# Will this change to a Trainium2 kernel pass its check?

The kernel runs 3 model parts in a row (whispe, codegen350, persimmon) on the 8 cores of one Trainium2 chip. It is written with Tile and Bass and kept as a source tree under src/, which a build step joins into one file. The check builds it, runs it in the instruction-level simulator with the race detector on, and compares the outputs with a reference. The source before the change passes.

## The change

~~~diff
--- a/src/common/attention.py
+++ b/src/common/attention.py
@@ -12,12 +12,13 @@
         return min(2 * b + 2, self.keys // 128) if self.causal else self.keys // 128
     def first(self, b, k):
         return max(0, 128 * k - 256 * b) if self.causal else 0
-def score_half(K, A, r, b, T):
-    S, m = K.sem, K.mem
+def score_half(K, A, r, b, T, banks=None):
+    S, m, banks = K.sem, K.mem, banks or A.score_banks
     q0 = 256 * b + 128 * T
     top = q0 + 128 if A.causal else A.keys
-    out = [m.bank(A.score_banks[h], 2 if A.keys > 512 else 1) for h in range(2)]
-    K.pe.wait_ge(S.mx, 4 * r + 2 * T)
+    out = [m.bank(banks[h], 2 if A.keys > 512 else 1) for h in range(2)]
+    if banks == A.score_banks:
+        K.pe.wait_ge(S.mx, 4 * r + 2 * T)
     spans = [(k, min(top, k + 512)) for k in range(0, top, 512)]
     for k0, k1 in spans:
         for h in range(2):
@@ -29,8 +30,8 @@
         for h in range(2):
             K.pe.matmul(out[h][:, q0:top], lhsT=m.ident[:], rhs=m.mask_qk[:], start=False, stop=True).then_inc(S.sc, 1)
     K.dve.wait_ge(S.sc, 4 * r + 2 * T + 2)
-    n = A.score_banks[1] - A.score_banks[0]
-    both = m.bank(A.score_banks[0], 2 * n).rearrange("q (h k) -> q h k", h=2)[:, :, 0:top]
+    n = banks[1] - banks[0]
+    both = m.bank(banks[0], 2 * n).rearrange("q (h k) -> q h k", h=2)[:, :, 0:top]
     K.dve.tensor_reduce(out=m.mcol[:, r % 2, T::2], in_=both, axis=AX.X, op=ALU.max, negate=True).then_inc(S.mx, 2)
 def maxima_row(K, A, r, b):
     S, m, n = K.sem, K.mem, A.piece0[r]
@@ -51,6 +52,7 @@
     if n >= 2:
         K.pe.wait_ge(S.ex, n - 1)
     diagonal = A.causal and 128 * k >= 256 * b
+    K.pe.matmul(bank[:, 0:256], lhsT=m.ident[:], rhs=m.qn[:, 0:256], start=True, stop=True)
     for h in range(2):
         at = 256 * h + f
         ins = K.pe.matmul(bank[:, at : 256 * h + 256], lhsT=m.ka[:, h, 128 * k : 128 * k + 128], rhs=m.qa[:, h, 256 * b + f : 256 * b + 256], start=True, stop=not diagonal)
--- a/src/common/vectors.py
+++ b/src/common/vectors.py
@@ -1,16 +1,14 @@
 from src.common.kit import BF, rows_of
 def quad_tables(K):
     S, m = K.sem, K.mem
-    K.pe.wait_ge(S.qe, 9)
     for a in range(4):
-        K.pe.matmul(m.bank(4 + a)[:, 0:256], lhsT=m.spread[rows_of(a)][0:4], rhs=m.vecq[rows_of(a)][0:4], start=True, stop=True).then_inc(S.tp4, 1)
+        K.pe.matmul(m.bank(a)[:, 0:256], lhsT=m.spread[rows_of(a)][0:4], rhs=m.vecq[rows_of(a)][0:4], start=True, stop=True).then_inc(S.tp4, 1)
     for a in (0, 2):
         K.act.wait_ge(S.tp4, a + 2)
-        K.act.copy(out=m.tableq[:, a : a + 2, :], in_=m.bank(4 + a, 2).rearrange("p (a c) -> p a c", a=2)[:, :, 0:256]).then_inc(S.tq4, 1)
+        K.act.copy(out=m.tableq[:, a : a + 2, :], in_=m.bank(a, 2).rearrange("p (a c) -> p a c", a=2)[:, :, 0:256]).then_inc(S.tq4, 1)
 def later_vectors(K):
     S, m = K.sem, K.mem
     out = m.bank(7).bitcast(BF)
-    K.pe.wait_ge(S.tq4, 2)
     for v in range(4):
         part = m.vecb[:, v:256:2] if v < 2 else m.vecb[:, 128 * (v - 2) : 128 * (v - 1)]
         ins = K.pe.transpose(out[:, 32 * v : 32 * v + 24], part, m.ident[0:24, 0:24])
--- a/src/schedule.py
+++ b/src/schedule.py
@@ -25,7 +25,9 @@
 def whispe_heads(K):
     A = first.HEADS
     K.act.preload_act_table_set("exp_and_others")
-    consts.warm(K, 44, 6)
+    vectors.quad_tables(K)
+    consts.warm(K, 36, 6)
+    K.pe.wait_ge(K.sem.tq4, 2)
     stats(K, 0)
     for i in (0, 1):
         norm_in.normalize(K, i)
@@ -50,15 +52,15 @@
     keep(K, 2)
     exchange.hello(K)
     tables.widen(K)
-    vectors.quad_tables(K)
     K.pe.wait_ge(K.sem.hev, 20)
     K.pe.wait_ge(K.sem.hevv, 4)
-    for T in range(2):
-        attention.score_half(K, A, 0, 0, T)
-        K.pe.wait_ge(K.sem.tq4, 2)
-        consts.warm(K, (12, 20)[T], 6)
+    K.pe.wait_ge(K.sem.qe, 8)
+    attention.score_half(K, A, 0, 0, 0)
+    K.pe.wait_ge(K.sem.qe, 9)
+    consts.warm(K, 8, 4)
+    attention.score_half(K, A, 0, 0, 1, banks=(4, 6))
+    attention.maxima_row(K, A, 0, 0)
     vectors.later_vectors(K)
-    attention.maxima_row(K, A, 0, 0)
     tables.turn(K)
     K.pe.wait_ge(K.sem.aug, 12)
 def stats(K, b):
@@ -69,21 +71,23 @@
         qkv.keep(K, b, x)
 def whispe_rounds(K):
     A = first.HEADS
+    ahead = {(0, 0): (1, 0), (0, 3): (1, 1), (0, 5): (2, 0), (1, 2): (2, 1)}
     for b in range(3):
         for k in range(6):
             attention.piece(K, A, b, b, k)
             if k:
                 attention.values(K, A, b, b, k - 1)
-            if b < 2 and k in (1, 3):
-                attention.score_half(K, A, b + 1, b + 1, k // 2)
+            if (b, k) in ahead:
+                r, T = ahead[b, k]
+                attention.score_half(K, A, r, r, T)
             if b == 2 and k == 0:
                 quadnorm.combine(K, 0)
                 oproj.finish(K, 0)
-            if b == 2 and k == 2:
+            if b == 2 and k == 3:
                 quadnorm.turn(K, 0, 0)
-            if b and k == 3:
+            if b and k == 4:
                 oproj.turn(K, b - 1)
-            if b and k == 4:
+            if b and k == 5:
                 oproj.project(K, b - 1)
         if b < 2:
             attention.maxima_row(K, A, b + 1, b + 1)
@@ -92,6 +96,7 @@
             exchange.wait_hello(K)
         oproj.deal_mix(K, b)
     quadnorm.combine(K, 1)
+    consts.warm(K, 16, 0)
 def whispe_ffn(K):
     for m in range(4):
         ffn1.up(K, 0, m)
@@ -111,26 +116,22 @@
         if m == 1:
             quadnorm.turn(K, 2, 2)
     ffn1.down_first(K, 1)
+    pieces1(K, 1)
+    deal1(K, 1)
     out1.add(K, 0)
     norm2.read(K, 0)
-    pieces1(K, 1)
-    deal1(K, 1)
-    quadnorm.combine(K, 3)
-    norm2.finish(K, 0)
     for m in range(4):
         ffn1.up(K, 2, m)
         if m == 1:
-            quadnorm.turn(K, 3, 0)
+            quadnorm.combine(K, 3)
+            norm2.finish(K, 0)
+    ffn1.down_first(K, 2)
+    quadnorm.turn(K, 3, 0)
     out1.add(K, 1)
     norm2.read(K, 1)
-    ffn1.down_first(K, 2)
+    pieces1(K, 2)
     quadnorm.combine(K, 4)
     norm2.finish(K, 1)
-    pieces1(K, 2)
-    quadnorm.turn(K, 4, 1)
-    deal1(K, 2)
-    out1.send(K, 0)
-    out1.send(K, 1)
 def pieces1(K, b):
     for n, T in ffn1.PIECES:
         ffn1.down(K, b, n, T)
@@ -140,6 +141,10 @@
 def codegen(K):
     A = second.HEADS
     heads2(K, 0)
+    quadnorm.turn(K, 4, 1)
+    deal1(K, 2)
+    out1.send(K, 0)
+    out1.send(K, 1)
     ffn2.up(K, 0, 0)
     ffn2.gelu(K, 0, 0)
     heads2(K, 1)
~~~

## Review

The change touches attention.py, vectors.py and schedule.py. What order does src/schedule.py give to the stages of whispe_heads before the change?

~~~text
$ cat -n src/schedule.py | sed -n '1,80p'
1	from src.codegen350 import config as second
2	from src.codegen350 import ffn as ffn2
3	from src.codegen350 import loads as loads2
4	from src.codegen350 import norm as norm2
5	from src.codegen350 import out as out2
6	from src.codegen350 import qkv as qkv2
7	from src.codegen350 import tables
8	from src.common import attention, consts, exchange, quadnorm, stream, vectors
9	from src.common.exchange import SENT, SHARED
10	from src.persimmon import config as third
11	from src.persimmon import ffn as ffn3
12	from src.persimmon import loads as loads3
13	from src.persimmon import norm as norm3
14	from src.persimmon import out as out3
15	from src.whispe import config as first
16	from src.whispe import ffn as ffn1
17	from src.whispe import loads as loads1
18	from src.whispe import norm_in, oproj, qkv
19	from src.whispe import out as out1
20	def prelude(K):
21	    consts.vectors(K)
22	    consts.units(K)
23	    consts.masks(K)
24	    consts.first_columns(K)
25	def whispe_heads(K):
26	    A = first.HEADS
27	    K.act.preload_act_table_set("exp_and_others")
28	    consts.warm(K, 44, 6)
29	    stats(K, 0)
30	    for i in (0, 1):
31	        norm_in.normalize(K, i)
32	        norm_in.turn(K, i)
33	    consts.warm(K, 12, 6)
34	    stats(K, 1)
35	    norm_in.gain(K, 0)
36	    for i in (2, 3):
37	        norm_in.normalize(K, i)
38	        norm_in.turn(K, i)
39	    stats(K, 2)
40	    qkv.project(K, 0)
41	    norm_in.gain(K, 1)
42	    keep(K, 0)
43	    for i in (4, 5):
44	        norm_in.normalize(K, i)
45	        norm_in.turn(K, i)
46	    qkv.project(K, 1)
47	    norm_in.gain(K, 2)
48	    keep(K, 1)
49	    qkv.project(K, 2)
50	    keep(K, 2)
51	    exchange.hello(K)
52	    tables.widen(K)
53	    vectors.quad_tables(K)
54	    K.pe.wait_ge(K.sem.hev, 20)
55	    K.pe.wait_ge(K.sem.hevv, 4)
56	    for T in range(2):
57	        attention.score_half(K, A, 0, 0, T)
58	        K.pe.wait_ge(K.sem.tq4, 2)
59	        consts.warm(K, (12, 20)[T], 6)
60	    vectors.later_vectors(K)
61	    attention.maxima_row(K, A, 0, 0)
62	    tables.turn(K)
63	    K.pe.wait_ge(K.sem.aug, 12)
64	def stats(K, b):
65	    for i in (2 * b, 2 * b + 1):
66	        norm_in.stats(K, i)
67	def keep(K, b):
68	    for x in range(3):
69	        qkv.keep(K, b, x)
70	def whispe_rounds(K):
71	    A = first.HEADS
72	    for b in range(3):
73	        for k in range(6):
74	            attention.piece(K, A, b, b, k)
75	            if k:
76	                attention.values(K, A, b, b, k - 1)
77	            if b < 2 and k in (1, 3):
78	                attention.score_half(K, A, b + 1, b + 1, k // 2)
79	            if b == 2 and k == 0:
80	                quadnorm.combine(K, 0)
~~~

quad_tables at line 53 came after the qkv stages, and the change moves it to the very front, next to preload_act_table_set. Which banks, waits and increments does src/common/attention.py use in score_half, maxima_row, piece and values?

~~~text
$ cat -n src/common/attention.py | sed -n '1,80p'
1	from dataclasses import dataclass
2	from src.common.kit import ACT, ALU, AX, BF, block, heads
3	SCALE = 0.125
4	@dataclass(frozen=True)
5	class Attention:
6	    keys: int
7	    causal: bool
8	    piece0: dict
9	    score_banks: tuple
10	    mix_bank: int
11	    def chunks(self, b):
12	        return min(2 * b + 2, self.keys // 128) if self.causal else self.keys // 128
13	    def first(self, b, k):
14	        return max(0, 128 * k - 256 * b) if self.causal else 0
15	def score_half(K, A, r, b, T):
16	    S, m = K.sem, K.mem
17	    q0 = 256 * b + 128 * T
18	    top = q0 + 128 if A.causal else A.keys
19	    out = [m.bank(A.score_banks[h], 2 if A.keys > 512 else 1) for h in range(2)]
20	    K.pe.wait_ge(S.mx, 4 * r + 2 * T)
21	    spans = [(k, min(top, k + 512)) for k in range(0, top, 512)]
22	    for k0, k1 in spans:
23	        for h in range(2):
24	            last = not A.causal and k1 == top
25	            ins = K.pe.matmul(out[h][:, k0:k1], lhsT=m.qn[heads(h), q0 : q0 + 128], rhs=m.kn[heads(h), k0:k1], start=True, stop=not A.causal or k1 < top)
26	            if last:
27	                ins.then_inc(S.sc, 1)
28	    if A.causal:
29	        for h in range(2):
30	            K.pe.matmul(out[h][:, q0:top], lhsT=m.ident[:], rhs=m.mask_qk[:], start=False, stop=True).then_inc(S.sc, 1)
31	    K.dve.wait_ge(S.sc, 4 * r + 2 * T + 2)
32	    n = A.score_banks[1] - A.score_banks[0]
33	    both = m.bank(A.score_banks[0], 2 * n).rearrange("q (h k) -> q h k", h=2)[:, :, 0:top]
34	    K.dve.tensor_reduce(out=m.mcol[:, r % 2, T::2], in_=both, axis=AX.X, op=ALU.max, negate=True).then_inc(S.mx, 2)
35	def maxima_row(K, A, r, b):
36	    S, m, n = K.sem, K.mem, A.piece0[r]
37	    out = m.bank(4 + n % 2).bitcast(BF)[64:65, 0:512]
38	    K.pe.wait_ge(S.mx, 4 * r + 4)
39	    if n >= 2:
40	        K.pe.wait_ge(S.ex, n - 1)
41	    for i in range(4):
42	        ins = K.pe.transpose(out[:, 128 * i : 128 * i + 128], m.mcol[:, r % 2, i : i + 1], m.ident[:])
43	    ins.then_inc(S.mr, 1)
44	    K.act.wait_ge(S.mr, r + 1)
45	    K.act.copy(out=m.qa[64:65, :, block(b)], in_=out.rearrange("o (h q) -> o h q", h=2)).then_inc(S.mq, 1)
46	def piece(K, A, r, b, k):
47	    S, m, n, f = K.sem, K.mem, A.piece0[r] + k, A.first(b, k)
48	    bank = m.bank(4 + n % 2)
49	    if k == 0:
50	        K.pe.wait_ge(S.mq, r + 1)
51	    if n >= 2:
52	        K.pe.wait_ge(S.ex, n - 1)
53	    diagonal = A.causal and 128 * k >= 256 * b
54	    for h in range(2):
55	        at = 256 * h + f
56	        ins = K.pe.matmul(bank[:, at : 256 * h + 256], lhsT=m.ka[:, h, 128 * k : 128 * k + 128], rhs=m.qa[:, h, 256 * b + f : 256 * b + 256], start=True, stop=not diagonal)
57	        if diagonal:
58	            ins = K.pe.matmul(bank[:, at : at + 128], lhsT=m.ident[:], rhs=m.mask_kq[:], start=False, stop=True)
59	    ins.then_inc(S.s2, 1)
60	    K.act.wait_ge(S.s2, n + 1)
61	    if n >= 4:
62	        K.act.wait_ge(S.av, n - 3)
63	    both = bank.rearrange("k (h q) -> k h q", h=2)
64	    K.act.activation(out=m.pT[:, n % 4, :, f:256], in_=both[:, :, f:256], func=ACT.Exp, scale=SCALE).then_inc(S.ex, 1)
65	def values(K, A, r, b, k):
66	    S, m, n = K.sem, K.mem, A.piece0[r] + k
67	    bank = m.bank(A.mix_bank)
68	    K.pe.wait_ge(S.ex, n + 1)
69	    if k == 0 and r:
70	        K.pe.wait_ge(S.mix, r)
71	        if r == 4:
72	            K.pe.wait_ge(S.mg, 4)
73	    for T in range(2):
74	        if A.causal and 128 * k >= 256 * b + 128 * (T + 1):
75	            continue
76	        for h in range(2):
77	            ins = K.pe.matmul(
78	                bank[:, 65 * (2 * T + h) : 65 * (2 * T + h) + 65], lhsT=m.pT[:, n % 4, h, 128 * T : 128 * T + 128], rhs=m.v[:, k, h, :],
79	                start=(k, T, h) == (0, 0, 0), stop=k == A.chunks(b) - 1, skip_group_check=True,
80	            )
~~~

score_half waits on mx only for its own banks; piece gets a matmul over all rows of qn columns 0 to 255, for every round that calls it. Open hazards so far: qn read against later writers, bank 4 to 7 sharing. The change puts bank 0 to 3 under quad_tables, bank 4 to 7 under the second score half, and reorders the early users. Which lines of src/ take a PSUM bank?

~~~text
$ grep -rnE '\.bank\(|score_banks|mix_bank|def bank' src
src/common/arena.py:63:    def bank(self, i, n=1):
src/common/consts.py:54:    out = K.mem.bank(7).bitcast(BF)
src/common/consts.py:61:        K.pe.matmul(K.mem.bank(bank)[:, 0:128], lhsT=K.mem.ident[:], rhs=K.mem.ident[:], start=True, stop=True)
src/common/vectors.py:6:        K.pe.matmul(m.bank(4 + a)[:, 0:256], lhsT=m.spread[rows_of(a)][0:4], rhs=m.vecq[rows_of(a)][0:4], start=True, stop=True).then_inc(S.tp4, 1)
src/common/vectors.py:9:        K.act.copy(out=m.tableq[:, a : a + 2, :], in_=m.bank(4 + a, 2).rearrange("p (a c) -> p a c", a=2)[:, :, 0:256]).then_inc(S.tq4, 1)
src/common/vectors.py:12:    out = m.bank(7).bitcast(BF)
src/common/fold.py:4:    S, m, out = K.sem, K.mem, K.mem.bank(6)[:, 0:256]
src/common/fold.py:19:    K.dve.tensor_tensor(out=m.y[:, f, :], in0=m.bank(6)[:, 0:256], in1=residual, op=ALU.add).then_inc(S.yq, 1)
src/common/quadnorm.py:5:    return K.mem.bank(7 if q < 3 else 6)
src/common/attention.py:9:    score_banks: tuple
src/common/attention.py:10:    mix_bank: int
src/common/attention.py:19:    out = [m.bank(A.score_banks[h], 2 if A.keys > 512 else 1) for h in range(2)]
src/common/attention.py:32:    n = A.score_banks[1] - A.score_banks[0]
src/common/attention.py:33:    both = m.bank(A.score_banks[0], 2 * n).rearrange("q (h k) -> q h k", h=2)[:, :, 0:top]
src/common/attention.py:37:    out = m.bank(4 + n % 2).bitcast(BF)[64:65, 0:512]
src/common/attention.py:48:    bank = m.bank(4 + n % 2)
src/common/attention.py:67:    bank = m.bank(A.mix_bank)
src/common/attention.py:84:    rows = m.bank(A.mix_bank)[:, 0:260].rearrange("q (g c) -> q g c", g=4)
src/common/ffn.py:4:    return K.mem.bank(t % 4 // 2)[:, 256 * (t % 2) : 256 * (t % 2) + 256]
src/common/ffn.py:22:            K.mem.bank(2 + d % 4), lhsT=l[:, 128 * T : 128 * T + 128], rhs=r[:, 512 * n : 512 * n + 512],
src/common/ffn.py:33:    (K.act.copy if T == 0 else K.dve.tensor_copy)(out=dst, in_=K.mem.bank(2 + d % 4)).then_inc((S.ea, S.ev)[T], 1)
src/whispe/config.py:4:HEADS = Attention(keys=768, causal=False, piece0={0: 0, 1: 6, 2: 12}, score_banks=(0, 2), mix_bank=6)
src/whispe/norm_in.py:23:    return K.mem.bank(2 * (b % 2), 2).bitcast(BF).rearrange("p (c t) -> p c t", c=8)
src/whispe/qkv.py:5:def bank_qk(K, b):
src/whispe/qkv.py:6:    return K.mem.bank(4 + b % 2)
src/whispe/qkv.py:7:def bank_v(K, b):
src/whispe/qkv.py:8:    return K.mem.bank(6 + b % 2)[:, 0:256]
src/whispe/oproj.py:14:    out = m.bank(7).bitcast(BF)[:, 640:896]
src/whispe/oproj.py:26:    S, m, out = K.sem, K.mem, K.mem.bank(7)[:, 0:256]
src/persimmon/out.py:8:    S, m, out = K.sem, K.mem, K.mem.bank(6 + n % 2)[:, 0:128]
src/codegen350/config.py:6:HEADS = Attention(keys=512, causal=True, piece0={3: 18, 4: 22}, score_banks=(2, 3), mix_bank=7)
src/codegen350/tables.py:15:    out = m.bank(7).bitcast(BF)
src/codegen350/ffn.py:22:    out = m.bank(HEADS.mix_bank).bitcast(BF)[:, 640:896]
src/codegen350/qkv.py:15:    outs = (m.bank(2)[:, 0:256], m.bank(2)[:, 256:512], m.bank(3)[:, 0:256])
src/codegen350/qkv.py:29:        K.act.copy(out=m.turn_q[:, x, :], in_=m.bank(2)[:, 256 * x : 256 * x + 256]).then_inc(S.rq, 1)
src/codegen350/qkv.py:31:    K.act.copy(out=m.turn_v[:], in_=m.bank(3)[:, 0:256]).then_inc(S.vt, 1)
src/codegen350/qkv.py:43:        K.pe.matmul(m.bank(4 + x)[:, 0:256], lhsT=m.swap[:], rhs=m.turn_q[:, x, :], start=True, stop=True).then_inc(S.sw, 1)
src/codegen350/qkv.py:47:        K.dve.tensor_tensor(out=m.turn_1[:, x, :], in0=m.bank(4 + x)[:, 0:256], in1=m.sin[:, block(b)], op=ALU.mult).then_inc(S.r1, 1)
src/codegen350/qkv.py:58:    out = m.bank(3).bitcast(BF)[:, 512:768]
~~~

quad_tables reads spread and vecq on PE, and in the old order qe 9 stood before that read. Which waits or increments in src/common/consts.py order the vecq load and the spread copy before a PE read?

~~~text
$ cat -n src/common/consts.py | sed -n '1,70p'
1	from src.common.kit import ALU, AX, BF, F32, row, rows_of
2	def units(K):
3	    nc, m = K.nc, K.mem
4	    nc.gpsimd.memset(m.ident[:], 1.0)
5	    nc.gpsimd.affine_select(out=m.ident[:], in_=m.ident[:], pattern=[[-1, 128]], compare_op=ALU.is_equal, fill=0.0, base=0, channel_multiplier=1)
6	    nc.vector.memset(m.ones[:], 1.0)
7	    nc.vector.memset(m.half[:], -0.5)
8	    nc.vector.memset(m.sel[:], 0.0)
9	    nc.vector.tensor_reduce(out=m.s16[:], in_=m.ident[:].rearrange("k (r p) -> k p r", r=8), axis=AX.X, op=ALU.add)
10	    for T in range(2):
11	        nc.vector.tensor_copy(out=m.sel[:, T, 16 * T : 16 * T + 16], in_=m.s16[:])
12	    nc.vector.tensor_reduce(out=m.s32[:], in_=m.ident[:].rearrange("k (j t) -> k t j", j=4), axis=AX.X, op=ALU.add)
13	    for j in range(4):
14	        nc.vector.tensor_scalar(out=m.quad[:, j, :], in0=m.s32[:], scalar1=0.25, scalar2=None, op0=ALU.mult)
15	def masks(K):
16	    nc, m = K.nc, K.mem
17	    for mask, sign in ((m.mask_qk, 1), (m.mask_kq, -1)):
18	        nc.gpsimd.memset(mask[:], 0.0)
19	        nc.gpsimd.affine_select(out=mask[:], in_=mask[:], pattern=[[-sign, 128]], compare_op=ALU.is_ge, fill=-1e30, base=0, channel_multiplier=sign)
20	    pairs, unit = (t[:].rearrange("k (i e) -> k i e", e=2) for t in (m.swap, m.ident))
21	    nc.vector.tensor_scalar(out=pairs[:, :, 0], in0=unit[:, :, 1], scalar1=-1.0, scalar2=None, op0=ALU.mult)
22	    nc.vector.tensor_copy(out=pairs[:, :, 1], in_=unit[:, :, 0])
23	    for t, eng in ((m.ka, nc.gpsimd), (m.qa, nc.vector)):
24	        eng.memset(t[64:128].rearrange("p h t -> p (h t)").bitcast(F32), 0.0)
25	    nc.gpsimd.memset(m.ka[64:65, :, :], 1.0)
26	    nc.gpsimd.memset(m.v[:, :, :, 64:65], 1.0)
27	    for a in range(4):
28	        rows = rows_of(a)
29	        unit = m.ident[rows, 32 * a : 32 * a + 4][0:4].unsqueeze(2).broadcast_to([4, 4, 32])
30	        nc.gpsimd.tensor_copy(out=m.spread[rows][0:4].rearrange("p (j t) -> p j t", j=4), in_=unit)
31	def vectors(K):
32	    nc, m, ins = K.nc, K.mem, K.ins
33	    w = lambda n: ins["whispe_" + n]
34	    load = lambda dst, src: nc.scalar.dma_start(out=dst, in_=src)
35	    for at, n in ((0, "g_a"), (4, "b_a")):
36	        load(m.veca[at : at + 4, :], w(n).rearrange("(j c) -> j c", j=4))
37	    load(m.veca[8:9, 0:128], row(w("b_q")))
38	    load(m.veca[8:9, 128:256], row(w("b_k")))
39	    load(m.bv1[:], row(w("b_v")))
40	    for a, n in enumerate(("whispe_g_m", "whispe_b_m", "codegen350_g_a", "codegen350_b_a")):
41	        load(m.vecq[rows_of(a)][0:4], ins[n].rearrange("(j c) -> j c", j=4))
42	    at = 0
43	    for n in ("whispe_b_up", "codegen350_b_up", "persimmon_b_up", "persimmon_g_m", "persimmon_b_m"):
44	        src = ins[n].rearrange("(r c) -> r c", c=256)
45	        load(m.vecb[at : at + src.shape[0]], src)
46	        at += src.shape[0]
47	    for t, n in ((m.rcos, "cos"), (m.rsin, "sin")):
48	        load(t[:], ins["codegen350_" + n].rearrange("(i p) f -> p i f", p=128))
49	    load(m.bo1[:], row(w("b_o")))
50	    load(m.bd12[0:1], row(w("b_down")))
51	    load(m.bd12[32:33], row(ins["codegen350_b_down"]))
52	def first_columns(K):
53	    nc, m = K.nc, K.mem
54	    out = K.mem.bank(7).bitcast(BF)
55	    for v in range(4):
56	        part = m.veca[:, v:256:2] if v < 2 else m.veca[:, 128 * (v - 2) : 128 * (v - 1)]
57	        nc.tensor.transpose(out[:, 32 * v : 32 * v + 9], part, m.ident[0:9, 0:9])
58	    nc.vector.tensor_copy(out=m.cola[:], in_=out[:, 0:128].rearrange("p (v r) -> p v r", v=4)[:, :, 0:9])
59	def warm(K, n, bank):
60	    for _ in range(n):
61	        K.pe.matmul(K.mem.bank(bank)[:, 0:128], lhsT=K.mem.ident[:], rhs=K.mem.ident[:], start=True, stop=True)
~~~

The lines of consts.py carry no semaphore: vectors, units and masks use nc directly, so an outer frame must order them. Where does src/schedule.py call prelude and whispe_heads, and what stands between them?

~~~text
$ cat -n src/schedule.py | sed -n '232,262p'
232	def weights(K):
233	    stream.stream(K, 0, loads1.first_loads(K))
234	    stream.stream(K, first.load("wo0"), loads1.loads(K))
235	    stream.stream(K, second.load("wq"), loads2.loads(K))
236	    stream.stream(K, third.load("wu0"), loads3.loads(K))
237	def layers(K):
238	    S, m = K.sem, K.mem
239	    prelude(K)
240	    done = {(S.got0, 1): [K.y0[:, :]], (S.got1, 1): [K.y1[:, :]], **{(S.got2[n], 1): [K.y2[n][:, :]] for n in range(4)}, (S.fin, 2): [*(t[:] for t in m.placed), m.psum[:]]}
241	    with K.tc.tile_critical(name="layers", done=done):
242	        weights(K)
243	        whispe_heads(K)
244	        whispe_rounds(K)
245	        whispe_ffn(K)
246	        codegen(K)
247	        persimmon(K)
248	        finish(K)
249	    K.sp.dma_start(out=K.outs[0][:, :], in_=K.y0[:, :])
250	    K.sp.dma_start(out=K.outs[1][:, :], in_=K.y1[:, :])
251	    for n in range(4):
252	        K.sp.dma_start(out=K.outs[2][:, 512 * n : 512 * n + 512], in_=K.y2[n][:, :])
~~~

The critical opens at schedule.py line 241 after the prelude at line 239. Moved quad_tables frees banks 0 to 3 early, and stats and norm_in.turn follow. In src/whispe/norm_in.py which banks, waits and counts do turn and gain use, and on which engines?

~~~text
$ cat -n src/whispe/norm_in.py | sed -n '1,60p'
1	from src.common.kit import ACT, ALU, BF, EPS, block
2	from src.common.stream import landed
3	from src.whispe.config import load
4	def stats(K, i):
5	    S, m = K.sem, K.mem
6	    st, mv, rstd = m.stat1[:, i], m.mv1[:, i, :], m.rstd1[:, i : i + 1]
7	    K.dve.wait_ge(*landed(K, load(f"x{i}")))
8	    for g in range(2):
9	        ins = K.dve.bn_stats(out=st[:, g, :], in_=m.x[:, i, 512 * g : 512 * g + 512])
10	    ins.then_inc(S.dv, 1)
11	    K.dve.wait_ge(S.dv, 2 * i + 1)
12	    K.dve.bn_aggr(out=mv, in_=st.rearrange("p g s -> p (g s)")).then_inc(S.dv, 1)
13	    K.dve.wait_ge(S.dv, 2 * i + 2)
14	    K.dve.tensor_scalar(out=rstd, in0=mv[:, 1:2], scalar1=EPS, scalar2=None, op0=ALU.add).then_inc(S.st, 1)
15	    K.pool.wait_ge(S.st, i + 1)
16	    K.pool.tensor_tensor(out=rstd, in0=rstd, in1=m.half[:], op=ALU.pow).then_inc(S.pw1, 1)
17	def normalize(K, i):
18	    S, m = K.sem, K.mem
19	    K.dve.wait_ge(S.pw1, i + 1)
20	    x = m.x[:, i, :]
21	    K.dve.tensor_scalar(out=x, in0=x, scalar1=m.mv1[:, i, 0:1], scalar2=m.rstd1[:, i : i + 1], op0=ALU.subtract, op1=ALU.mult).then_inc(S.nrm, 1)
22	def turned(K, b):
23	    return K.mem.bank(2 * (b % 2), 2).bitcast(BF).rearrange("p (c t) -> p c t", c=8)
24	def turn(K, i):
25	    S, m, b = K.sem, K.mem, i // 2
26	    K.pe.wait_ge(S.nrm, i + 1)
27	    if b == 2 and i % 2 == 0:
28	        K.pe.wait_ge(S.hev, 8)
29	    for c in range(8):
30	        j, u = divmod(c, 2)
31	        at = 128 * (i % 2)
32	        ins = K.pe.transpose(turned(K, b)[:, c, at : at + 128], m.x[:, i, 256 * j + u : 256 * (j + 1) : 2], m.ident[:])
33	    ins.then_inc(S.tr, 1)
34	def gain(K, b):
35	    S, m = K.sem, K.mem
36	    engines = (K.act,) if b < 2 else (K.act, K.dve)
37	    for eng in engines:
38	        eng.wait_ge(S.tr, 2 * b + 2)
39	    for c in range(8):
40	        j, u = divmod(c, 2)
41	        g, bias = m.cola[:, u, j : j + 1], m.cola[:, u, 4 + j : 5 + j]
42	        out, src = m.h1[:, c, block(b)], turned(K, b)[:, c, :]
43	        if b == 2 and c >= 4:
44	            K.dve.tensor_scalar(out=out, in0=src, scalar1=g, scalar2=bias, op0=ALU.mult, op1=ALU.add).then_inc(S.hevv, 1)
45	        else:
46	            K.act.activation(out=out, in_=src, func=ACT.Identity, scale=g, bias=bias).then_inc(S.hev, 1)
47	def wait_chunk(K, b, c):
48	    if b < 2:
49	        K.pe.wait_ge(K.sem.hev, 8 * b + c + 1)
50	    elif c >= 4:
51	        K.pe.wait_ge(K.sem.hevv, c - 3)
52	    else:
53	        K.pe.wait_ge(K.sem.hev, 16 + c + 1)
~~~

Open hazards: qe 8 against the banks 4 to 7 that keep reads. In src/whispe/qkv.py which banks, waits and increments do project and keep carry?

~~~text
$ cat -n src/whispe/qkv.py | sed -n '1,60p'
1	from src.common.kit import ACT, block, halves_first, heads
2	from src.common.stream import landed
3	from src.whispe.config import load
4	from src.whispe.norm_in import wait_chunk
5	def bank_qk(K, b):
6	    return K.mem.bank(4 + b % 2)
7	def bank_v(K, b):
8	    return K.mem.bank(6 + b % 2)[:, 0:256]
9	def project(K, b):
10	    S, m, o = K.sem, K.mem, bank_qk(K, b)
11	    if b == 2:
12	        K.pe.wait_ge(S.qe, 3)
13	    for x, (w, name) in enumerate(((m.wq1, "wq"), (m.wk1, "wk"))):
14	        K.pe.wait_ge(*landed(K, load(name)))
15	        for c in range(8):
16	            if x == 0:
17	                wait_chunk(K, b, c)
18	            ins = K.pe.matmul(o[:, 256 * x : 256 * x + 256], lhsT=w[:, c, :], rhs=m.h1[:, c, block(b)], start=c == 0, stop=c == 7)
19	        ins.then_inc(S.q, 1)
20	    K.pe.wait_ge(*landed(K, load("wv")))
21	    for T in range(2):
22	        out, at = bank_v(K, b)[:, 128 * T : 128 * T + 128], 256 * b + 128 * T
23	        K.pe.matmul(out, lhsT=m.ones[0:1, 0:128], rhs=m.bv1[:], start=True, stop=False)
24	        for c in range(8):
25	            ins = K.pe.matmul(out, lhsT=m.h1[:, c, at : at + 128], rhs=m.wv1[:, c, :], start=False, stop=c == 7)
26	    ins.then_inc(S.q, 1)
27	def keep(K, b, x):
28	    S, m = K.sem, K.mem
29	    K.act.wait_ge(S.q, 3 * b + max(x + 1, 2))
30	    if x == 2:
31	        K.act.copy(out=m.v[:, 2 * b : 2 * b + 2, :, 0:64], in_=bank_v(K, b).rearrange("p (T h c) -> p T h c", T=2, h=2)).then_inc(S.qe, 1)
32	        return
33	    dst, apart = ((m.qn, m.qa), (m.kn, m.ka))[x]
34	    bias = m.cola[:, 2 + x, 8:9]
35	    out = dst[:, block(b)]
36	    src = bank_qk(K, b)[:, 256 * x : 256 * x + 256]
37	    if x == 0:
38	        out, src = halves_first(out), src.rearrange("q (s T p) -> q s T p", s=8, T=2)
39	    K.act.activation(out=out, in_=src, func=ACT.Identity, bias=bias).then_inc(S.qe, 1)
40	    if b == 0:
41	        K.pool.wait_ge(S.pw1, 6)
42	    K.pool.wait_ge(S.qe, 3 * b + x + 1)
43	    for h in range(2):
44	        K.pool.tensor_copy(out=apart[0:64, h, block(b)], in_=dst[heads(h), block(b)]).then_inc(S.aug, 1)
~~~

The lines show qe 1 to 9 on Activation alone: with qe 8 qn and kn are whole, and with qe 9 banks 4 to 7 are read out. The new matmul in piece reads qn columns 0 to 255 in each round. Which waits in src/codegen350/qkv.py hold a later write of qn back?

~~~text
$ cat -n src/codegen350/qkv.py | sed -n '1,75p'
1	from src.codegen350.config import AUG0, CHUNKS, Q0, load
2	from src.common import quadnorm
3	from src.common.kit import ALU, BF, block, heads
4	from src.common.stream import landed
5	T0 = 3
6	def project(K, b):
7	    S, m = K.sem, K.mem
8	    K.pe.wait_ge(*quadnorm.arrived(K, 3 + b))
9	    if b == 0:
10	        K.pe.wait_ge(S.ea, 6)
11	        K.pe.wait_ge(S.ev, 6)
12	    else:
13	        K.pe.wait_ge(S.rq, 2)
14	        K.pe.wait_ge(S.ve, 1)
15	    outs = (m.bank(2)[:, 0:256], m.bank(2)[:, 256:512], m.bank(3)[:, 0:256])
16	    for out, w, name in zip(outs, (m.wq2, m.wk2, m.wv2), ("wq", "wk", "wv")):
17	        K.pe.wait_ge(*landed(K, load(name)))
18	        for c in range(CHUNKS):
19	            ins = K.pe.matmul(out, lhsT=w[:, c, :], rhs=quadnorm.gathered(K, b, c), start=c == 0, stop=c == CHUNKS - 1)
20	        ins.then_inc(S.q, 1)
21	def take(K, b):
22	    S, m = K.sem, K.mem
23	    if b:
24	        K.act.wait_ge(S.sw, 2)
25	        K.act.wait_ge(S.t2, T0 + 2)
26	        K.act.wait_ge(S.vtt, 1)
27	    for x in range(2):
28	        K.act.wait_ge(S.q, Q0 + 3 * b + 2)
29	        K.act.copy(out=m.turn_q[:, x, :], in_=m.bank(2)[:, 256 * x : 256 * x + 256]).then_inc(S.rq, 1)
30	    K.act.wait_ge(S.q, Q0 + 3 * b + 3)
31	    K.act.copy(out=m.turn_v[:], in_=m.bank(3)[:, 0:256]).then_inc(S.vt, 1)
32	def rotate(K, b):
33	    S, m = K.sem, K.mem
34	    if b == 0:
35	        K.pool.wait_ge(S.colv, 2)
36	        K.dve.wait_ge(S.colv, 2)
37	    else:
38	        K.pe.wait_ge(S.r1, 2)
39	        K.pool.wait_ge(S.aug, AUG0 + 4)
40	    for x in range(2):
41	        n = 2 * b + x
42	        K.pe.wait_ge(S.rq, n + 1)
43	        K.pe.matmul(m.bank(4 + x)[:, 0:256], lhsT=m.swap[:], rhs=m.turn_q[:, x, :], start=True, stop=True).then_inc(S.sw, 1)
44	        K.pool.wait_ge(S.rq, n + 1)
45	        K.pool.tensor_tensor(out=m.turn_2[:, x, :], in0=m.turn_q[:, x, :], in1=m.cos[:, block(b)], op=ALU.mult).then_inc(S.t2, 1)
46	        K.dve.wait_ge(S.sw, n + 1)
47	        K.dve.tensor_tensor(out=m.turn_1[:, x, :], in0=m.bank(4 + x)[:, 0:256], in1=m.sin[:, block(b)], op=ALU.mult).then_inc(S.r1, 1)
48	        K.dve.wait_ge(S.r1, n + 1)
49	        K.dve.wait_ge(S.t2, T0 + n + 1)
50	        K.dve.tensor_tensor(out=(m.qn, m.kn)[x][:, block(b)], in0=m.turn_1[:, x, :], in1=m.turn_2[:, x, :], op=ALU.add).then_inc(S.rr, 1)
51	    K.pool.wait_ge(S.t2, T0 + 2 * b + 2)
52	    for x, (src, dst) in enumerate(((m.qn, m.qa), (m.kn, m.ka))):
53	        K.pool.wait_ge(S.rr, 2 * b + x + 1)
54	        for h in range(2):
55	            K.pool.tensor_copy(out=dst[0:64, h, block(b)], in_=src[heads(h), block(b)]).then_inc(S.aug, 1)
56	def turn_values(K, b):
57	    S, m = K.sem, K.mem
58	    out = m.bank(3).bitcast(BF)[:, 512:768]
59	    K.pe.wait_ge(S.vt, b + 1)
60	    if b:
61	        K.pe.wait_ge(S.ve, 1)
62	    for T in range(2):
63	        ins = K.pe.transpose(out[:, 128 * T : 128 * T + 128], m.turn_v[:, 128 * T : 128 * T + 128], m.ident[:])
64	    ins.then_inc(S.vtt, 1)
65	    K.act.wait_ge(S.vtt, b + 1)
66	    K.act.copy(out=m.v[:, 2 * b : 2 * b + 2, :, 0:64], in_=out.rearrange("p (T h c) -> p T h c", T=2, h=2)).then_inc(S.ve, 1)
67	def wait_heads(K):
68	    S = K.sem
69	    K.pe.wait_ge(S.rr, 4)
70	    K.pe.wait_ge(S.aug, AUG0 + 8)
71	    K.pe.wait_ge(S.ve, 2)
~~~

The codegen write of qn waits for sw of a later PE matmul, behind the pieces. Open: the critical's entry, and the reordered feed-forward stages. How does src/common/quadnorm.py wait and count in combine, turn, finish and arrived?

~~~text
$ cat -n src/common/quadnorm.py | sed -n '1,75p'
1	from src.common.exchange import HERE, gather
2	from src.common.kit import ALU, BF, EPS
3	DV0 = 12
4	def chain_bank(K, q):
5	    return K.mem.bank(7 if q < 3 else 6)
6	def read(K, q, src):
7	    S, st, mv = K.sem, K.mem.stat[:, q, :], K.mem.mv[:, q, :]
8	    K.dve.bn_stats(out=st, in_=src).then_inc(S.dv, 1)
9	    K.dve.wait_ge(S.dv, DV0 + 4 * q + 1)
10	    K.dve.bn_aggr(out=mv, in_=st).then_inc(S.dv, 1)
11	    K.dve.wait_ge(S.dv, DV0 + 4 * q + 2)
12	    K.dve.scalar_tensor_tensor(out=mv[:, 1:2], in0=mv[:, 0:1], scalar=mv[:, 0:1], in1=mv[:, 1:2], op0=ALU.mult, op1=ALU.add).then_inc(S.cmb, 1)
13	def combine(K, q):
14	    S, m = K.sem, K.mem
15	    K.pe.wait_ge(S.cmb, q + 1)
16	    K.pe.matmul(chain_bank(K, q)[:, 256:258], lhsT=m.quad[:].rearrange("k j t -> k (j t)"), rhs=m.mv[:, q, :], start=True, stop=True).then_inc(S.cmo, 1)
17	def finish(K, q, src, gain=None, bias=None):
18	    S, m = K.sem, K.mem
19	    mom = chain_bank(K, q)[:, 256:258]
20	    cent, out, var, rstd = m.cent[:, q % 2, :], m.hq[:, q % 2, :], m.var[:, q : q + 1], m.rstd[:, q : q + 1]
21	    K.dve.wait_ge(S.cmo, q + 1)
22	    K.dve.tensor_scalar(out=var, in0=mom[:, 0:1], scalar1=mom[:, 0:1], scalar2=mom[:, 1:2], op0=ALU.mult, op1=ALU.subtract).then_inc(S.dv, 1)
23	    K.dve.wait_ge(S.dv, DV0 + 4 * q + 3)
24	    K.dve.tensor_scalar(out=var, in0=var, scalar1=-1.0, scalar2=EPS, op0=ALU.mult, op1=ALU.add).then_inc(S.vr, 1)
25	    K.pool.wait_ge(S.vr, q + 1)
26	    K.pool.tensor_tensor(out=rstd, in0=var, in1=m.half[:], op=ALU.pow).then_inc(S.pw, 1)
27	    if gain is not None:
28	        K.dve.scalar_tensor_tensor(out=cent, in0=src, scalar=mom[:, 0:1], in1=gain, op0=ALU.subtract, op1=ALU.mult).then_inc(S.dv, 1)
29	        K.dve.wait_ge(S.dv, DV0 + 4 * q + 4)
30	    K.dve.wait_ge(S.pw, q + 1)
31	    if q >= 2:
32	        K.dve.wait_ge(S.tq, q - 1)
33	    if gain is not None:
34	        K.dve.scalar_tensor_tensor(out=out, in0=cent, scalar=rstd, in1=bias, op0=ALU.mult, op1=ALU.add).then_inc(S.hq, 1)
35	    else:
36	        K.dve.tensor_scalar(out=out, in0=src, scalar1=mom[:, 0:1], scalar2=rstd, op0=ALU.subtract, op1=ALU.mult).then_inc(S.hq, 1)
37	def turn(K, q, slot):
38	    S, m = K.sem, K.mem
39	    out = chain_bank(K, q).bitcast(BF)[:, 640:896]
40	    K.pe.wait_ge(S.hq, q + 1)
41	    for u in range(2):
42	        t = K.pe.transpose(out[:, 128 * u : 128 * u + 128], m.hq[:, q % 2, u:256:2], m.ident[:])
43	    t.then_inc(S.tq, 1)
44	    K.act.wait_ge(S.tq, q + 1)
45	    K.act.copy(out=m.hT[:, q, :], in_=out).then_inc(S.hs, 1)
46	    K.pool.wait_ge(S.hs, q + 1)
47	    gather(K, m.every[:, slot], m.hT[:, q, :], S.r_h[q])
48	def gathered(K, slot, c):
49	    j, u = divmod(c, 2)
50	    at = 32 * (4 * u + j)
51	    return K.mem.every[:, slot, :, at : at + 32]
52	def arrived(K, q):
53	    return K.sem.r_h[q], HERE
~~~

quadnorm.py lines 9 to 29 need dv strictly as read q, finish q, read q+1; the order of q 3, then q 4, keeps that after the change. Banks 6 and 7 carry the moments. Which waits guard bank 6 in src/common/fold.py, and what do its fold steps count?

~~~text
$ cat -n src/common/fold.py | sed -n '1,40p'
1	from src.common.exchange import HERE, place_rows
2	from src.common.kit import ALU, quarter, rows_of
3	def fold(K, f, slot, at):
4	    S, m, out = K.sem, K.mem, K.mem.bank(6)[:, 0:256]
5	    if f:
6	        K.pe.wait_ge(S.yq, f)
7	        K.pe.wait_ge(S.hs, f + 3 if f < 3 else f + 2)
8	    for j in range(4):
9	        K.pe.matmul(out[rows_of(j)], lhsT=m.ones[at : at + 1, 0:32], rhs=m.bd12[at : at + 1, quarter(j)], start=True, stop=False)
10	    for n in range(2):
11	        K.pe.wait_ge(S.r_p[f][n], HERE)
12	        for T in range(2):
13	            for j in (2 * n, 2 * n + 1):
14	                t = K.pe.matmul(out[rows_of(j)], lhsT=m.sel[:, T, :], rhs=m.pe[:, slot, T, quarter(j)], start=False, stop=T == 1)
15	    t.then_inc(S.fo, 1)
16	def output_rows(K, f, residual):
17	    S, m = K.sem, K.mem
18	    K.dve.wait_ge(S.fo, f + 1)
19	    K.dve.tensor_tensor(out=m.y[:, f, :], in0=m.bank(6)[:, 0:256], in1=residual, op=ALU.add).then_inc(S.yq, 1)
20	def send_rows(K, f, dst):
21	    K.pool.wait_ge(K.sem.yq, f + 1)
22	    place_rows(K, dst, K.mem.y[:, f, :], K.sem.r_y[f])
~~~

fold.py line 7 makes fold 1 wait for hs 4, which quadnorm line 45 gives in turn 3; the change still puts turn 3 before out1.add 1. The entry of tile_critical is open for the quad_tables reads of vecq and spread. What do the pages in docs say of it with done?

~~~text
$ grep -rnE tile_critical docs
(library or docs, not printed)
~~~

The grep in docs pointed to programming-models/02-tile.md lines 118 to 140 on critical sections. With done given, does the entry still wait for each prelude writer whose memory the body touches?

~~~text
$ cat -n docs/trainium-docs/programming-models/02-tile.md | sed -n '112,165p'
(library or docs, not printed)
~~~

By lines 151 to 153 of the page, where done is given Tile holds a body instruction back until what came earlier on its tensors is done; by line 118 it adds no waits among the body's own instructions. So the early quad_tables matmuls wait for vecq and spread, which the prelude writes. Each hazard named appears closed.

## Verdict

1. quad_tables moves to the head of whispe_heads and to banks 0 to 3. Formerly qe 9 stood before it. Now the done rule of the critical makes its matmuls wait for the vecq load and spread; tq4 2 on PE precedes norm_in.turn, which reuses those banks.
2. The first score half waits for hev 20, hevv 4 (banks 0 to 3 read out) and qe 8 (qn, kn whole). The second uses banks 4 to 7 without mx; qe 9, the last keep on Activation, frees them.
3. maxima_row writes bank 4 after mx 4, so the reduction of banks 4 to 7 is over. later_vectors (bank 7), values (bank 6) and piece 1 (bank 5) follow on PE.
4. The added matmul in piece is overwritten by start=True where f is 0; elsewhere Exp reads f:256 only. Its bank has the waits mq and ex. The codegen350 write of qn waits for sw from a later PE matmul.
5. Scores ahead keep mx and sc in order; the mcol column that round 2 reuses was read by the maxima_row of round 0. The warm at bank 0 follows mx 12.
6. In the feed-forward, dv keeps read 3, finish 3, read 4, finish 4. Turn 3 (hs 4) precedes fold 1.
7. The weightiest risk is a deadlock through heads2 0 ahead of turn 4 and deal 2: it needs gather 3, ea 6 and ev 6, all issued earlier. No cycle appears.

Forecast: passes.

## The check

~~~text
tile_stack_whispe_codegen350_persimmon.py: 32 modules, 1303 lines
Relative error of output 0 in the simulator: 3.332e-03
Relative error of output 1 in the simulator: 4.743e-03
Relative error of output 2 in the simulator: 5.639e-03
1 passed
~~~

## What the pass rests on

The check passed with relative errors of 3.332e-03, 4.743e-03 and 5.639e-03, so no hazard fired. The second score half uses banks 4 to 7 with the mx wait skipped, and qe 9 stands before it. Does the race detector report bank 6 once that wait on PE is gone?

The wait for qe 9 on PE before the second score half guards bank 6. There keep(2, 2) on Activation copies v from bank_v(2), which is bank 6, and gives the ninth qe. The banks (4, 6) of score_half make head 1 write bank 6 from its start, and the mx wait is skipped for those banks. With qe 8 alone, the q and k parts in bank 4 are read out, yet nothing read orders the PE write of bank 6 after the Activation read.

~~~diff
--- a/src/schedule.py
+++ b/src/schedule.py
@@ -56,7 +56,6 @@
     K.pe.wait_ge(K.sem.hevv, 4)
     K.pe.wait_ge(K.sem.qe, 8)
     attention.score_half(K, A, 0, 0, 0)
-    K.pe.wait_ge(K.sem.qe, 9)
     consts.warm(K, 8, 4)
     attention.score_half(K, A, 0, 0, 1, banks=(4, 6))
     attention.maxima_row(K, A, 0, 0)
~~~

A data race: the race detector likely names the PE matmul of score_half into bank 6 against the Activation copy of v in keep, at src/whispe/qkv.py line 31.

~~~text
tile_stack_whispe_codegen350_persimmon.py: 32 modules, 1302 lines
E   concourse.bass_interp.WorkerRaceCondition: Worker process crashed during simulation: 1 (exit code 1), 2 (exit code 1), 3 (exit code 1), 4 (exit code 1), 5 (exit code 1), 6 (exit code 1), 7 (exit code 1), 8 (exit code 1)
E   Worker 1 raised bass_rust.PsumBankConflict: PSUM bank conflict (core 0): PE WRITE(banks) and the earlier Activation READ(banks) both use PSUM bank 6, partitions 0-31, and nothing orders them: the earlier instruction is Activation instruction #50 and engine PE is only synchronized with Activation instructions through #49. Two engines may not access one 2048-byte PSUM bank within the same 32-partition quadrant at the same time, reads included and whether or not their bytes overlap (here partitions 0-127 on Activation and 0-127 on PE): the bank is one single-ported RAM per partition and the hardware does not arbitrate. On trn2 the NEFF runs to completion and NRT reports TRAINIUM_NC_ERROR_TYPE_PSUM_COLLISION (NRT_EXEC_COMPLETED_WITH_ERR, code 1004), a colliding read can return corrupted data and a colliding Activation or DVE write is mostly dropped; measured for every pairing of a PE write, an Activation read or write and a DVE read or write in one block, clean across quadrants and across banks. Order the two with a semaphore wait, or put them on different banks. (neuron-cc's schedul
E   Prior Instruction I-760 : ACT TensorCopy wait:S[q]>=9 out=[dt.bfloat16@timed_kernel/v_148_set+520:[[780, 128], [65, 4], [1, 64]]] in=[dt.float32@banks_set+3072:[[4096, 128], [1, 256]]]  update:S[qe]++1 layer=timed_kernel
E   Current Instruction I-794 :  PE Matmult out=[dt.float32@banks_set+3072:[[4096, 128], [1, 512]]] in=[dt.bfloat16@timed_kernel/kn_145_set+49152:[[768, 64], [1, 512]], dt.bfloat16@timed_kernel/qn_144_set+49280:[[768, 64], [1, 128]]] start_tensor_calc=True stop_tensor_calc=True tile_size=(64, 128) tile_position=(64, 0)  layer=timed_kernel
E   Prior READ AP: PhysicalAccessPattern(ap=[[4096, 128], [1, 256]], offset=3072, dtype=dt.float32, dynamic_ap_info=None, memref='banks', memsetref='banks_set', shape_register=None, bass_ap=None)
E   Current WRITE AP: PhysicalAccessPattern(ap=[[4096, 128], [1, 512]], offset=3072, dtype=dt.float32, dynamic_ap_info=None, memref='banks', memsetref='banks_set', shape_register=None, bass_ap=None)
E   Prior Instruction Traceback:
E     File "test_sim_stack_whispe_codegen350_persimmon.py", line 1161, in test_tile_stack_whispe_codegen350_persimmon
E       _rtest()
E     File "test_sim_stack_whispe_codegen350_persimmon.py", line 867, in test_tile_stack_whispe_codegen350_persimmon
E       _ret = tile_stack_whispe_codegen350_persimmon_kernel(tc, ins, outs)
E     File "src/main.py:23, in tile_stack_whispe_codegen350_persimmon_kernel
E       schedule__layers(K)
E     File "src/schedule.py:247, in schedule__layers
E       schedule__whispe_heads(K)
E     File "src/schedule.py:52, in schedule__whispe_heads
E       schedule__keep(K, 2)
E     File "src/schedule.py:70, in schedule__keep
E       whispe_qkv__keep(K, b, x)
E     File "src/whispe/qkv.py:31, in whispe_qkv__keep
E       K.act.copy(out=m.v[:, 2 * b : 2 * b + 2, :, 0:64], in_=whispe_qkv__bank_v(K, b).rearrange("p (T h c) -> p T h c", T=2, h=2)).then_inc(S.qe, 1)
E   Current Instruction Traceback:
E     File "test_sim_stack_whispe_codegen350_persimmon.py", line 1161, in test_tile_stack_whispe_codegen350_persimmon
E       _rtest()
E     File "test_sim_stack_whispe_codegen350_persimmon.py", line 867, in test_tile_stack_whispe_codegen350_persimmon
E       _ret = tile_stack_whispe_codegen350_persimmon_kernel(tc, ins, outs)
E     File "src/main.py:23, in tile_stack_whispe_codegen350_persimmon_kernel
E       schedule__layers(K)
E     File "src/schedule.py:247, in schedule__layers
E       schedule__whispe_heads(K)
E     File "src/schedule.py:60, in schedule__whispe_heads
E       common_attention__score_half(K, A, 0, 0, 1, banks=(4, 6))
E     File "src/common/attention.py:26, in common_attention__score_half
E       ins = K.pe.matmul(out[h][:, k0:k1], lhsT=m.qn[common_kit__heads(h), q0 : q0 + 128], rhs=m.kn[common_kit__heads(h), k0:k1], start=True, stop=not A.causal or k1 < top)
E   (The other workers' errors are in this exception's `raised`, and on stderr.)
1 failed
~~~

## Why

The second half of `score_half` in round 0 now takes banks 4 to 7 and skips the `mx` wait. In `src/whispe/qkv.py`, `keep(K, 2, 2)` copies v out of bank 6 on Activation and gives the ninth `qe`. In `src/schedule.py`, PE waits for `qe` 9 before that half writes bank 6, and the check passed.

With only that wait removed, the check failed with PsumBankConflict on bank 6: PE's matmul in `score_half` against that Activation copy, with PE synchronized only through Activation instruction #49, not #50. The runs do not isolate the other moved steps, such as `quad_tables` or the feed-forward order.

The pattern to carry away: PE's first write to bank 6 after the v copy of block 2 held where PE had waited for `qe` 9, and failed where that wait was gone.

Read before the verdict: src/schedule.py:1-80, src/common/attention.py:1-80, src/common/consts.py:1-70, src/schedule.py:232-262, src/whispe/norm_in.py:1-60, src/whispe/qkv.py:1-60, src/codegen350/qkv.py:1-75, src/common/quadnorm.py:1-75, src/common/fold.py:1-40, docs/trainium-docs/programming-models/02-tile.md:112-165.
